# Will this change to a Trainium2 kernel pass its check?

The kernel runs 3 model parts in a row (swinl, fnetl, tinyllama) on the 8 cores of one Trainium2 chip. It is written with Tile and Bass and kept as a source tree under src/, which a build step joins into one file. The check builds it, runs it in the instruction-level simulator with the race detector on, and compares the outputs with a reference. The source before the change passes.

## The change

~~~diff
--- a/src/fnetl/rows.py
+++ b/src/fnetl/rows.py
@@ -1,4 +1,3 @@
-from src.common.gather import to_rank0
 from src.common.lanes import copy
 from src.common.types import BF16
 def send(k, name, dst, src, a, blocks, *after):
@@ -6,15 +5,13 @@
         lo, n = 64 * h + 16 * a, 16 * blocks
         out = dst[:, a : a + blocks, 512 * h : 512 * h + 512]
         k.exchange.send(f"{name}_{h}", out, src[lo : lo + n, :], *after, repeat="R (a b) f -> S (R b) a f", sizes={"a": blocks})
-def send_rank0(k, name, dst, src, blocks, *after):
-    def pieces(r):
-        out = []
-        for a in range(blocks):
-            for h in range(2):
-                lo = 64 * h + 16 * a
-                out.append((dst[16 * r : 16 * r + 16, a, 512 * h : 512 * h + 512], src[lo : lo + 16, :]))
-        return out
-    to_rank0(k, name, pieces, *after)
+def rest_pieces(k, r):
+    out = []
+    for a in range(2):
+        for h in range(2):
+            lo = 64 * h + 16 * a
+            out.append((k.t["y1g"][16 * r : 16 * r + 16, a, 512 * h : 512 * h + 512], k.t["y1r"][lo : lo + 16, :]))
+    return out
 def transpose(k, a, name, banks):
     nc, t = k.nc, k.t
     for h, lane in enumerate((k.dve, k.act)):
--- a/src/schedule.py
+++ b/src/schedule.py
@@ -1,5 +1,6 @@
 from src import stores
 from src.common import consts
+from src.common.gather import to_rank0
 from src.common.kernel import Kernel
 from src.common.types import ACT
 from src.common.warm import warm
@@ -135,19 +136,26 @@
     inputs.scale(k)
     gate_up.matmuls(k, 0, {})
     gate_up.silu(k, 0)
-    parts = lambda: fnetl_mlp.add_parts(k, (0, 1), (6, 7))
-    gate_up.matmuls(k, 1, {6: lambda: gate_up.transpose(k, 0), 9: parts, 14: lambda: rest_norm(k)})
+    gate_up.matmuls(
+        k,
+        1,
+        {
+            6: lambda: gate_up.transpose(k, 0),
+            8: lambda: fnetl_mlp.add_parts(k, (0, 1), (6, 7)),
+            10: lambda: mlp.finish(k, "d", 2, ((32, 64), (64, 80)), k.at["y0_read"]),
+            12: lambda: rest_norm(k),
+            14: lambda: rest_rows(k),
+        },
+    )
     gate_up.silu(k, 1)
-    mlp.finish(k, "d", 2, ((32, 64), (64, 80)), k.at["y0_read"])
     down.first_half(k)
-    rest_rows(k)
     gate_up.transpose(k, 1)
     down.second_half(k)
     down.finish(k)
+def rest_norm(k):
+    k.at["y1r"] = fnetl_mlp.second_norm(k, k.t["y1r"][:], 7)
 def rest_rows(k):
-    mlp.finish(k, "e", 4, ((0, 32),), k.at["y0_read"])
-    mlp.send_rest(k, k.at["y0d1"], k.at["y0e1"])
-def rest_norm(k):
-    done = fnetl_mlp.second_norm(k, k.t["y1r"][:], 7)
-    rows.send_rank0(k, "y1r", k.t["y1g"], k.t["y1r"], 2, done)
+    mlp.finish(k, "e", 6, ((0, 32),), k.at["y0_read"])
+    pieces = lambda r: mlp.rest_pieces(k, r) + rows.rest_pieces(k, r)
+    to_rank0(k, "rest", pieces, k.at["y0d1"], k.at["y0e1"], k.at["y1r"])
 
--- a/src/stores.py
+++ b/src/stores.py
@@ -1,7 +1,7 @@
 ARRIVALS = {
     "xg": ("xg0", "xg1"),
-    "y0ng": ("y0ng", "y0ng_own"),
-    "y1g": ("y1c_0", "y1c_1", "y1r", "y1r_own"),
+    "y0ng": ("rest", "rest_own"),
+    "y1g": ("y1c_0", "y1c_1", "rest", "rest_own"),
     **{f"y2g{n}": (f"y2_{n}",) for n in range(4)},
 }
 def arrivals(k):
--- a/src/swinl/mlp.py
+++ b/src/swinl/mlp.py
@@ -1,4 +1,3 @@
-from src.common.gather import to_rank0
 from src.common.lanes import copy
 from src.common.types import ACT, OP
 from src.swinl.config import BATCHES, HIDDEN_TILES
@@ -64,7 +63,6 @@
         k.at[f"y0{batch}{n}"] = done
         if batch == "c":
             k.exchange.send(f"xg{n}", t["xg"][:, :, c], t["y0"][80:128, c], done, repeat="R (a b) f -> S (R b) a f", sizes={"a": 3})
-def send_rest(k, *after):
-    rows = lambda r: [(k.t["y0ng"][16 * r : 16 * r + 16, g, :], k.t["y0"][16 * g : 16 * g + 16, :]) for g in range(5)]
-    to_rank0(k, "y0ng", rows, *after)
+def rest_pieces(k, r):
+    return [(k.t["y0ng"][16 * r : 16 * r + 16, g, :], k.t["y0"][16 * g : 16 * g + 16, :]) for g in range(5)]
 
~~~

## Review

The diff folds two rank 0 gathers, "y0ng" and "y1r", into one named "rest", and moves mlp.finish calls into hooks of gate_up.matmuls. This look starts from to_rank0 in the diff: where is it defined, who calls it, and which lines use the names y0ng, y1r, y1g, y0_read and rest?

~~~text
$ grep -rnE 'to_rank0|y0ng|y1r|y1g|y0_read|rest|ARRIVALS|arrivals|mlp\.finish|second_norm|add_parts' src
src/swinl/mlp.py:1:from src.common.gather import to_rank0
src/swinl/mlp.py:9:    blocks, arrivals = hi - lo, k.at[f"h2{batch}g"]
src/swinl/mlp.py:12:    step = 6 // len(arrivals)
src/swinl/mlp.py:14:    for i, arrived in enumerate(arrivals):
src/swinl/mlp.py:22:            if i == len(arrivals) - 1:
src/swinl/mlp.py:67:def send_rest(k, *after):
src/swinl/mlp.py:68:    rows = lambda r: [(k.t["y0ng"][16 * r : 16 * r + 16, g, :], k.t["y0"][16 * g : 16 * g + 16, :]) for g in range(5)]
src/swinl/mlp.py:69:    to_rank0(k, "y0ng", rows, *after)
src/swinl/plan.py:53:    ("y0ng", "out", 0, [128, 5, 768], BF16),
src/schedule.py:29:        k.close(done, stores.arrivals(k))
src/schedule.py:93:    mlp.finish(k, "c", 0, ((64, 128),))
src/schedule.py:118:    fnetl_mlp.add_parts(k, (2,), (0, 1))
src/schedule.py:120:    done = fnetl_mlp.second_norm(k, t["y1c"][:], 1)
src/schedule.py:121:    rows.send(k, "y1c", t["y1g"], t["y1c"], 2, 1, done)
src/schedule.py:138:    parts = lambda: fnetl_mlp.add_parts(k, (0, 1), (6, 7))
src/schedule.py:139:    gate_up.matmuls(k, 1, {6: lambda: gate_up.transpose(k, 0), 9: parts, 14: lambda: rest_norm(k)})
src/schedule.py:141:    mlp.finish(k, "d", 2, ((32, 64), (64, 80)), k.at["y0_read"])
src/schedule.py:143:    rest_rows(k)
src/schedule.py:147:def rest_rows(k):
src/schedule.py:148:    mlp.finish(k, "e", 4, ((0, 32),), k.at["y0_read"])
src/schedule.py:149:    mlp.send_rest(k, k.at["y0d1"], k.at["y0e1"])
src/schedule.py:150:def rest_norm(k):
src/schedule.py:151:    done = fnetl_mlp.second_norm(k, k.t["y1r"][:], 7)
src/schedule.py:152:    rows.send_rank0(k, "y1r", k.t["y1g"], k.t["y1r"], 2, done)
src/common/gather.py:7:def to_rank0(k, name, pieces, *after):
src/common/kernel.py:33:        rest = [self.arena.psum[:]] + [t[:] for n, t in self.t.items() if n not in early]
src/common/kernel.py:35:            done[lane.sem, lane.n] = list(rest)
src/tinyllama/down.py:44:        got, z = t[f"y2g{n}"][:], t["y1g"][:, 2, 512 * (n % 2) : 512 * (n % 2) + 512]
src/tinyllama/inputs.py:10:    z = t["y1g"][:, 2, :].rearrange("p (c k) -> p k c", k=8)
src/tinyllama/inputs.py:35:    m = k.act.mark(nc.scalar.activation(t["square"][:], t["y1g"][:, 2, :], ACT.Square, accum_out=ms[:, 0:1]))
src/fnetl/mlp.py:41:def add_parts(k, blocks, banks):
src/fnetl/mlp.py:58:def second_norm(k, out, bank):
src/fnetl/rows.py:1:from src.common.gather import to_rank0
src/fnetl/rows.py:17:    to_rank0(k, name, pieces, *after)
src/fnetl/plan.py:13:    ("y1r", "x2", 16384, [128, 512], BF16),
src/fnetl/plan.py:30:    ("y1g", "out", 13824, [128, 3, 1024], BF16),
src/fnetl/fourier.py:23:    k.at["y0_read"] = k.pe.mark(inst)
src/stores.py:1:ARRIVALS = {
src/stores.py:3:    "y0ng": ("y0ng", "y0ng_own"),
src/stores.py:4:    "y1g": ("y1c_0", "y1c_1", "y1r", "y1r_own"),
(44 lines in all)
~~~

The grep puts to_rank0 at src/common/gather.py line 7, called from src/swinl/mlp.py 69 and src/fnetl/rows.py 17. Two transfers with separate names become one. This look asks how to_rank0 builds semaphores, counts, senders and the "_own" entry from the name, and which engine issues it.

~~~text
$ cat -n src/common/gather.py | sed -n '1,50p'
1	from concourse.libnrt import ArmIdentity
2	from concourse.replica_groups import CoreAddress, get_dma_mask_from_physical, logical_to_physical_core_id
3	def route(arm):
4	    phys = logical_to_physical_core_id(arm.logical - arm.logical % 8, arm.node_id_4)
5	    to = CoreAddress.from_physical(phys)
6	    return to.pnc, to.rid, get_dma_mask_from_physical(arm.pa.phys, phys)
7	def to_rank0(k, name, pieces, *after):
8	    got, sent = k.tc.alloc_semaphore(f"{name}_got", fresh=True), k.tc.alloc_semaphore(f"{name}_sent")
9	    n, g = len(pieces(0)), k.nc.gpsimd
10	    chip = [ArmIdentity(i, n=512) for i in range(8)]
11	    total = n * sum(route(arm)[2].bit_count() for arm in chip if arm.logical % 8)
12	    k.pool.wait(*after)
13	    for arm in g.switch_core_id():
14	        rank = arm.logical % 8
15	        engines = 0
16	        if rank:
17	            pid, rid, mask = route(arm)
18	            engines = mask.bit_count()
19	            for dst, src in pieces(rank):
20	                g.remote_dma(dst, src, remote_sem=got, local_sem=sent, pid=pid, routing_id=rid, dma_engine_mask=mask)
21	            g.sem_inc(got, total)
22	        if engines < 16:
23	            g.sem_inc(sent, n * (16 - engines))
24	    k.at[name] = got, total
25	    k.sent.append((sent, 16 * n))
26	    k.at[name + "_own"] = k.sp_side.load(pieces(0), *after)
~~~

The same grep puts the mlp.finish calls at src/schedule.py lines 93, 141 and 148. This look asks in which order the calls of the schedule stand up to line 80, and where the closing of the kernel at line 29 lies.

~~~text
$ cat -n src/schedule.py | sed -n '1,80p'
1	from src import stores
2	from src.common import consts
3	from src.common.kernel import Kernel
4	from src.common.types import ACT
5	from src.common.warm import warm
6	from src.fnetl import config as fnetl_config
7	from src.fnetl import first_norm, fourier
8	from src.fnetl import loads as fnetl_loads
9	from src.fnetl import mlp as fnetl_mlp
10	from src.fnetl import plan as fnetl_plan
11	from src.fnetl import rows, tables
12	from src.swinl import attention, ln_in, ln_mid
13	from src.swinl import loads as swinl_loads
14	from src.swinl import mix, mlp, oproj
15	from src.swinl import plan as swinl_plan
16	from src.tinyllama import down, gate_up, inputs
17	from src.tinyllama import loads as tiny_loads
18	from src.tinyllama import plan as tiny_plan
19	def run(tc, ins, outs):
20	    k = Kernel(tc, ins)
21	    for plan in (consts.PLAN, swinl_plan.PLAN, fnetl_plan.PLAN, tiny_plan.PLAN):
22	        k.put(plan)
23	    done = {}
24	    with tc.tile_critical(name="stack", done=done):
25	        start(k)
26	        swinl(k)
27	        fnetl(k)
28	        tinyllama(k)
29	        k.close(done, stores.arrivals(k))
30	    stores.run(k, outs)
31	def hot(k):
32	    return k.t["w_up1"][:].rearrange("p k c -> p (k c)")[:, :512]
33	def start(k):
34	    nc, t = k.nc, k.t
35	    for loads in (swinl_loads.stream(k), fnetl_loads.stream(k), tiny_loads.stream_gate_up(k), tiny_loads.stream_down(k)):
36	        k.stream.add(loads)
37	    nc.scalar.preload_act_table(ACT.Exp)
38	    swinl_loads.small(k)
39	    k.stream.until("w_v")
40	    k.rank = nc.sync.partition_id()
41	    swinl_loads.small_late(k)
42	    consts.first(k)
43	    k.pe.wait(k.at["ident"])
44	    warm(k, 46, 7, t["ident"], 128)
45	    ln_in.normalize(k)
46	    ln_in.columns(k)
47	    warm(k, 8, 7, t["ident"], 128)
48	    consts.reversal(k)
49	    k.at["v_ones"] = k.pool.mark(nc.gpsimd.memset(t["v"][:, :, :, 32:33], 1.0))
50	    nc.gpsimd.remote_dma_hostgen_rebase()
51	    ln_in.transposed(k)
52	    k.stream.until("w_o", k.at["hT5"])
53	    fnetl_loads.small(k)
54	    tiny_loads.small(k)
55	    k.stream.until("cos_d0")
56	    consts.windows(k)
57	    k.exchange.send("x_got", t["x_got"][:], t["xw"][:], k.at["x0"], k.at["x1"], k.at["w_v"], rearrange="R (S b) h f -> S (R b) h f")
58	    fnetl_loads.tables(k)
59	    k.at["y0_zero"] = k.pool.mark(nc.gpsimd.memset(t["y0"][:], 0.0))
60	    down.pad(k)
61	def swinl(k):
62	    nc = k.nc
63	    attention.run(k)
64	    nc.scalar.preload_act_table(ACT.Gelu_apprx_tanh)
65	    k.rank_act = nc.scalar.partition_id()
66	    k.stream.until("sin_d0", k.at["mix_got2_sent"])
67	    oproj.begin(k)
68	    mix.transpose(k, 0, 7)
69	    mix.transpose(k, 1, 4)
70	    oproj.add(k, 0)
71	    mix.transpose(k, 2, 5)
72	    oproj.add(k, 1)
73	    oproj.add(k, 2)
74	    ln_in.more_columns(k)
75	    tables.spread(k, (2, 3, 5, 6))
76	    k.pe.wait(k.at["w_up1"])
77	    warm(k, 4, 7, hot(k))
78	    ln_mid.normalize(k)
79	    ln_mid.transposed(k)
80	    ln_mid.send(k, "c")
~~~

The grep of src/ lists mlp.finish as used with bank arguments 0, 2 and 4, while the diff turns 4 into 6. This look asks what src/swinl/mlp.py does with that argument, and on which engines it works.

~~~text
$ cat -n src/swinl/mlp.py | sed -n '1,69p'
1	from src.common.gather import to_rank0
2	from src.common.lanes import copy
3	from src.common.types import ACT, OP
4	from src.swinl.config import BATCHES, HIDDEN_TILES
5	from src.swinl.ln_in import col
6	def up(k, batch, banks):
7	    nc, t = k.nc, k.t
8	    lo, hi = BATCHES[batch]
9	    blocks, arrivals = hi - lo, k.at[f"h2{batch}g"]
10	    w = t["w_up1"][:].rearrange("p k (c m) -> p k m c", m=HIDDEN_TILES)
11	    k.pe.wait(k.at["w_up1"])
12	    step = 6 // len(arrivals)
13	    outs, last = [], {}
14	    for i, arrived in enumerate(arrivals):
15	        for m in range(HIDDEN_TILES):
16	            if i == 0:
17	                k.take(banks[m])
18	                outs.append(k.arena.bank(banks[m])[:, : 128 * blocks])
19	            k.pe.wait(arrived)
20	            for kt in range(step * i, step * i + step):
21	                last[m] = nc.tensor.matmul(outs[m], lhsT=w[:, kt, m, :], rhs=t[f"h2{batch}g"][:, :, kt, :], start=kt == 0, stop=kt == 5)
22	            if i == len(arrivals) - 1:
23	                gelu(k, batch, m, outs[m], k.pe.mark(last[m]), banks[m])
24	def gelu(k, batch, m, out, ready, bank):
25	    blocks = BATCHES[batch][1] - BATCHES[batch][0]
26	    k.act.wait(ready)
27	    dst = k.t["hid" + batch][:, m].rearrange("p a (r b) -> p r a b", b=16)
28	    src = out.rearrange("p (r a b) -> p r a b", a=blocks, b=16)
29	    k.at[f"hid{batch}{m}"] = k.act.mark(k.nc.scalar.activation(dst, src, ACT.Gelu_apprx_tanh, bias=col(k, "b_up", m)))
30	    k.give([k.at[f"hid{batch}{m}"]], bank)
31	def down(k, batch, banks, lanes):
32	    nc, t = k.nc, k.t
33	    k.pe.wait(k.at["w_dn1"], *(k.at[f"hid{batch}{m}"] for m in range(HIDDEN_TILES)))
34	    lo, hi = BATCHES[batch]
35	    for i in range(hi - lo):
36	        done, b0 = [], banks[i % len(banks)]
37	        k.take(b0, b0 + 1)
38	        for n, lane in enumerate(lanes):
39	            out = k.arena.bank(b0 + n)[:, :384]
40	            for m in range(HIDDEN_TILES):
41	                inst = nc.tensor.matmul(out, lhsT=t["hid" + batch][:, m, i, :], rhs=t["w_dn1"][:, m, 384 * n : 384 * n + 384], start=m == 0, stop=m == 2)
42	            lane.wait(k.pe.mark(inst))
43	            done.append(copy(k, lane, t["part" + batch][:, i, 384 * n : 384 * n + 384], out))
44	            k.give([done[n]], b0 + n)
45	        k.at[f"part{batch}{i}"] = done
46	def send(k, batch, i, *after):
47	    dst, src = (k.t[name + batch][:, i, :] for name in ("red", "part"))
48	    k.exchange.send(f"red{batch}{i}", dst, src, k.at[f"part{batch}{i}"], *after, rearrange="R (S b) f -> S (R b) f")
49	def finish(k, batch, b0, rows, *after):
50	    nc, t = k.nc, k.t
51	    lo, hi = BATCHES[batch]
52	    k.take(b0, b0 + 1)
53	    for n in range(2):
54	        c, out = slice(384 * n, 384 * n + 384), k.arena.bank(b0 + n)[:, :384]
55	        nc.tensor.matmul(out, lhsT=t["ones"][:], rhs=t["b_dn1"][:, c], start=True, stop=False)
56	        for g in range(lo, hi):
57	            k.pe.wait(k.at[f"red{batch}{g - lo}"])
58	            at = 128 - 16 * g
59	            inst = nc.tensor.matmul(out, lhsT=t["wsel"][:, at : at + 128], rhs=t["red" + batch][:, g - lo, c], start=False, stop=g == hi - 1)
60	        k.dve.wait(k.pe.mark(inst), k.at["x1s1"], *after)
61	        for r0, r1 in rows:
62	            done = k.dve.mark(nc.vector.tensor_tensor(out=t["y0"][r0:r1, c], in0=out[r0:r1, :], in1=t["x1"][r0:r1, c], op=OP.add))
63	        k.give([done], b0 + n)
64	        k.at[f"y0{batch}{n}"] = done
65	        if batch == "c":
66	            k.exchange.send(f"xg{n}", t["xg"][:, :, c], t["y0"][80:128, c], done, repeat="R (a b) f -> S (R b) a f", sizes={"a": 3})
67	def send_rest(k, *after):
68	    rows = lambda r: [(k.t["y0ng"][16 * r : 16 * r + 16, g, :], k.t["y0"][16 * g : 16 * g + 16, :]) for g in range(5)]
69	    to_rank0(k, "y0ng", rows, *after)
~~~

In src/common/gather.py, line 8 allocates semaphores named name_got and name_sent, line 11 sets total to the piece count times the engine counts summed over ranks 1 to 7, and line 26 adds name_own. Line 29 of src/schedule.py passes stores.arrivals to k.close. Does k.close key the done dictionary so that "rest" can guard two tiles at once?

~~~text
$ cat -n src/common/kernel.py | sed -n '1,75p'
1	from src.common.arena import Arena
2	from src.common.exchange import Exchange
3	from src.common.lanes import Lane
4	from src.common.stream import Side, Stream
5	class Kernel:
6	    def __init__(self, tc, ins):
7	        self.tc, self.nc, self.ins = tc, tc.nc, ins
8	        nc = tc.nc
9	        self.pe, self.act, self.dve = Lane(tc, nc.tensor, "pe"), Lane(tc, nc.scalar, "act"), Lane(tc, nc.vector, "dve")
10	        self.pool, self.sp = Lane(tc, nc.gpsimd, "pool"), Lane(tc, nc.sync, "sp")
11	        self.arena = Arena(nc)
12	        self.t, self.at, self.sent = {}, {}, []
13	        self.bank_free = {b: () for b in range(8)}
14	        self.stream, self.exchange = Stream(self), Exchange(self)
15	        self.act_side, self.pool_side, self.sp_side = Side(self, self.act, "aside"), Side(self, self.pool, "pside"), Side(self, self.sp, "sside")
16	    def put(self, plan):
17	        for name, zone, offset, shape, dtype in plan:
18	            self.t[name] = self.arena.put(name, zone, offset, shape, dtype)
19	    def take(self, *banks):
20	        for b in banks:
21	            self.pe.wait(*self.bank_free[b])
22	    def give(self, marks, *banks):
23	        for b in banks:
24	            self.bank_free[b] = tuple(marks)
25	    def close(self, done, early):
26	        for sem, n in self.sent:
27	            self.pool.wait((sem, n))
28	        self.pool.mark(self.nc.gpsimd.memset(self.t["tiny"][:, 2:3], 0.0))
29	        early = dict(early)
30	        for name in list(early):
31	            for other in self.arena.aliases(name):
32	                early.setdefault(other, early[name])
33	        rest = [self.arena.psum[:]] + [t[:] for n, t in self.t.items() if n not in early]
34	        for lane in (self.pe, self.act, self.dve, self.pool):
35	            done[lane.sem, lane.n] = list(rest)
36	        for name, marks in early.items():
37	            for sem, n in marks:
38	                done.setdefault((sem, n), []).append(self.t[name][:])
~~~

The diff makes mlp.finish run on banks 2 and 3 (hook 10) and 6 and 7 (hook 14) inside gate_up.matmuls, where src/swinl/mlp.py line 52 takes the two banks. Which banks does gate_up.matmuls hold at hooks 8 to 14, and on which engine do its hooks stand?

~~~text
$ cat -n src/tinyllama/gate_up.py | sed -n '1,60p'
1	from src.common.types import ACT, BF16, OP
2	from src.tinyllama.config import CHUNKS
3	from src.tinyllama.inputs import ORDER
4	BANKS = ((0, 1), (4, 5))
5	def matmuls(k, c, between):
6	    nc, t = k.nc, k.t
7	    lo, hi = CHUNKS[c]
8	    k.take(*BANKS[c])
9	    for i, kt in enumerate(ORDER):
10	        k.pe.wait(k.at[f"hT3_{kt}"], k.at[f"w_gate{kt // 4}"], k.at[f"w_up3{kt // 4}"])
11	        for b, w in zip(BANKS[c], ("w_gate", "w_up3")):
12	            inst = nc.tensor.matmul(k.arena.bank(b)[:, : hi - lo], lhsT=t["hT3"][:, kt, :], rhs=t[w][:, kt, lo:hi], start=i == 0, stop=i == 15)
13	        if i in between:
14	            between[i]()
15	    k.at[f"gu{c}"] = k.pe.mark(inst)
16	def silu(k, c):
17	    nc, t = k.nc, k.t
18	    lo, hi = CHUNKS[c]
19	    g, u = (k.arena.bank(b)[:, : hi - lo] for b in BANKS[c])
20	    th, gated = t["th"][:, lo:hi], t["gated"][:, lo:hi]
21	    k.act.wait(k.at[f"gu{c}"], k.at["rms"])
22	    k.dve.wait(k.act.mark(nc.scalar.activation(th, g, ACT.Tanh, scale=t["ms"][:, 3:4])))
23	    k.dve.then(nc.vector.scalar_tensor_tensor(out=gated, in0=th, scalar=1.0, in1=g, op0=OP.add, op1=OP.mult))
24	    k.at[f"hid3_{c}"] = k.dve.mark(nc.vector.scalar_tensor_tensor(out=t["hid3"][:, lo:hi], in0=u, scalar=t["ms"][:, 4:5], in1=gated, op0=OP.mult, op1=OP.mult))
25	    k.give([k.at[f"hid3_{c}"]], *BANKS[c])
26	def transpose(k, c):
27	    nc, t = k.nc, k.t
28	    lo, hi = CHUNKS[c]
29	    b = 2 + c
30	    k.take(b)
31	    k.pe.wait(k.at[f"hid3_{c}"])
32	    pt = k.arena.bank(b, dtype=BF16)[:, :384].rearrange("p (k c) -> p k c", c=128)
33	    for j in range(3):
34	        at = lo + 128 * j
35	        w = min(128, hi - at)
36	        inst = nc.tensor.transpose(pt[:w, j, :], t["hid3"][:, at : at + w], t["ident"][:])
37	    k.act.wait(k.pe.mark(inst))
38	    if c == 0:
39	        done = k.act.mark(nc.scalar.copy(t["hidT3"][:, :3, :], pt))
40	    else:
41	        nc.scalar.copy(t["hidT3"][:, 3:5, :], pt[:, :2, :])
42	        done = k.act.mark(nc.scalar.copy(t["hidT3"][:64, 5, :], pt[:64, 2, :]))
43	    k.at[f"hidT3_{c}"] = done
44	    k.give([done], b)
~~~

The diff changes ARRIVALS in src/stores.py so that "y0ng" and "y1g" both name "rest" and "rest_own". What does arrivals(k) return for a semaphore that is named under two tiles, and what do the stores wait for?

~~~text
$ cat -n src/stores.py | sed -n '1,50p'
1	ARRIVALS = {
2	    "xg": ("xg0", "xg1"),
3	    "y0ng": ("y0ng", "y0ng_own"),
4	    "y1g": ("y1c_0", "y1c_1", "y1r", "y1r_own"),
5	    **{f"y2g{n}": (f"y2_{n}",) for n in range(4)},
6	}
7	def arrivals(k):
8	    return {name: [k.at[m] for m in marks] for name, marks in ARRIVALS.items()}
9	def run(k, outs):
10	    t, (y0, y1, y2) = k.t, outs
11	    for out, rows in (
12	        (y0[640:, :].rearrange("(g p) c -> p g c", p=128), t["xg"][:]),
13	        (y1.rearrange("(a p) c -> p a c", p=128), t["y1g"][:]),
14	        (y0[:640, :].rearrange("(g p) c -> p g c", p=128), t["y0ng"][:]),
15	    ):
16	        k.nc.sync.dma_start(out=out, in_=rows, cond=k.rank == 0)
17	    for n in range(4):
18	        queue, rank = ((k.nc.sync, k.rank), (k.nc.scalar, k.rank_act))[n % 2]
19	        queue.dma_start(out=y2[:, 512 * n : 512 * n + 512], in_=t[f"y2g{n}"][32:, :], cond=rank == 0)
~~~

Lines 36 to 38 of src/common/kernel.py append each tile of early under the (sem, n) keys of its marks, so "rest" keeps y0ng and y1g. Open hazards: reuse of the y1r and y0 bytes before the later send, banks 2, 3, 6 and 7, sem counts, sp and pool order. From the call sites at lines 93 to 152 of src/schedule.py: which calls precede and follow the moved ones?

~~~text
$ cat -n src/schedule.py | sed -n '81,153p'
81	    consts.pairs(k, fnetl_config.EPS)
82	    fnetl_loads.bias_row(k, k.at["x1_1"])
83	    ln_mid.send(k, "d", k.at["h2cg"])
84	    k.stream.until("sin_d1", k.at["h2cg"])
85	    tables.transpose(k)
86	    warm(k, 15, 1, hot(k))
87	    mlp.up(k, "c", (4, 5, 6))
88	    mlp.down(k, "c", (0, 2, 4), (k.dve, k.act))
89	    for i in range(3):
90	        mlp.send(k, "c", i)
91	    mlp.up(k, "d", (6, 7, 2))
92	    k.dve.wait(k.at["y0_zero"])
93	    mlp.finish(k, "c", 0, ((64, 128),))
94	    k.stream.until("w_gate0", k.at["xg1_sent"])
95	def fnetl(k):
96	    t = k.t
97	    fourier.residual(k)
98	    mlp.down(k, "d", (6, 2), (k.act, k.act))
99	    fourier.positions(k, 0, 5, k.dve)
100	    fourier.positions(k, 1, 6, k.act)
101	    ln_mid.send(k, "e", k.at["xg1"])
102	    fourier.channels(k)
103	    first_norm.run(k)
104	    warm(k, 4, 7, hot(k))
105	    mlp.up(k, "e", (6, 7, 0))
106	    first_norm.send(k, 2, 1)
107	    k.stream.until("w_gate2", k.at["x1g2_1_sent"])
108	    warm(k, 6, 7, hot(k))
109	    rows.transpose(k, 2, "x1g2", (2, 3))
110	    first_norm.send(k, 0, 2, k.at["x1g2_1"])
111	    warm(k, 3, 7, hot(k))
112	    fnetl_mlp.up(k, 2, 3, (0, 1, 6, 5))
113	    fnetl_mlp.down(k, 2, 2, 4, (k.dve, k.act))
114	    k.stream.until("w_up33", k.at["red2_2_sent"])
115	    mlp.down(k, "e", (6, 2), (k.act, k.act))
116	    for a in range(2):
117	        rows.transpose(k, a, "x1g0", (2, 3))
118	    fnetl_mlp.add_parts(k, (2,), (0, 1))
119	    warm(k, 6, 7, hot(k))
120	    done = fnetl_mlp.second_norm(k, t["y1c"][:], 1)
121	    rows.send(k, "y1c", t["y1g"], t["y1c"], 2, 1, done)
122	    k.stream.until("w_dn3_2", k.at["y1c_1_sent"], k.at["xT1_1"], *(k.at[f"redc{i}_sent"] for i in range(3)))
123	    fnetl_mlp.up(k, 0, 2, (6, 7))
124	    for a in range(2):
125	        fnetl_mlp.down(k, a, 0, (6, 2)[a], (k.act, k.act))
126	        fnetl_mlp.send(k, a, k.at["y1c_1"])
127	    for batch, n in (("d", 3), ("e", 2)):
128	        for i in range(n):
129	            mlp.send(k, batch, i)
130	    k.stream.until("w_dn3_3", *(k.at[f"rede{i}_sent"] for i in range(2)))
131	def tinyllama(k):
132	    inputs.gain(k)
133	    inputs.transposed(k)
134	    warm(k, 3, 6, hot(k))
135	    inputs.scale(k)
136	    gate_up.matmuls(k, 0, {})
137	    gate_up.silu(k, 0)
138	    parts = lambda: fnetl_mlp.add_parts(k, (0, 1), (6, 7))
139	    gate_up.matmuls(k, 1, {6: lambda: gate_up.transpose(k, 0), 9: parts, 14: lambda: rest_norm(k)})
140	    gate_up.silu(k, 1)
141	    mlp.finish(k, "d", 2, ((32, 64), (64, 80)), k.at["y0_read"])
142	    down.first_half(k)
143	    rest_rows(k)
144	    gate_up.transpose(k, 1)
145	    down.second_half(k)
146	    down.finish(k)
147	def rest_rows(k):
148	    mlp.finish(k, "e", 4, ((0, 32),), k.at["y0_read"])
149	    mlp.send_rest(k, k.at["y0d1"], k.at["y0e1"])
150	def rest_norm(k):
151	    done = fnetl_mlp.second_norm(k, k.t["y1r"][:], 7)
152	    rows.send_rank0(k, "y1r", k.t["y1g"], k.t["y1r"], 2, done)
~~~

Lines 139 to 152 show the y0ng copy stood behind first_half and the y1r copy in hook 14, inside rest_norm; both now stand at hook 14, y0ng earlier, y1r behind finish e. Plan lines in the earlier grep place y0ng in zone "out" at 0 and y1r in "x2" at 16384. Which tiles share those zones, and where does the source define zones and the Side class?

~~~text
$ grep -rnE '"(out|x2)"|class Side|ZONES|def (load|put|aliases|zone|wait|mark|then)\(|\("(y0|y1|part2|red2|part0|part1|red0|red1|partd|parte|redd|rede)", "' src
src/swinl/plan.py:34:    ("x1", "x2", 0, [128, 768], F32),
src/swinl/plan.py:35:    ("xn2", "x2", 3072, [128, 768], BF16),
src/swinl/plan.py:36:    ("y0", "x2", 4608, [128, 768], BF16),
src/swinl/plan.py:37:    ("h2c", "x2", 6144, [128, 6, 48], BF16),
src/swinl/plan.py:38:    ("h2d", "x2", 6720, [128, 6, 48], BF16),
src/swinl/plan.py:39:    ("h2e", "x2", 7296, [128, 6, 32], BF16),
src/swinl/plan.py:46:    ("parte", "w_l3", 65792, [128, 2, 768], BF16),
src/swinl/plan.py:49:    ("partd", "w_in", 6912, [128, 3, 768], BF16),
src/swinl/plan.py:50:    ("redd", "w_in", 11520, [128, 3, 768], BF16),
src/swinl/plan.py:51:    ("rede", "w_in", 16128, [128, 2, 768], BF16),
src/swinl/plan.py:52:    ("xg", "x2", 7680, [128, 3, 768], BF16),
src/swinl/plan.py:53:    ("y0ng", "out", 0, [128, 5, 768], BF16),
src/common/arena.py:2:ZONES = {
src/common/arena.py:10:    "out": 25600,
src/common/arena.py:11:    "x2": 17760,
src/common/arena.py:16:        total = sum(ZONES.values())
src/common/arena.py:19:        for zone, size in ZONES.items():
src/common/arena.py:24:    def put(self, name, zone, offset, shape, dtype):
src/common/arena.py:28:        assert offset % 32 == 0 and offset + size <= ZONES[zone], (name, offset, size)
src/common/arena.py:32:    def aliases(self, name):
src/common/stream.py:33:class Side:
src/common/stream.py:36:    def load(self, parts, *after):
src/common/lanes.py:4:    def mark(self, inst):
src/common/lanes.py:8:    def wait(self, *marks):
src/common/lanes.py:17:    def then(self, inst):
src/common/kernel.py:16:    def put(self, plan):
src/tinyllama/plan.py:18:    *((f"y2g{n}", "out", 19968 + 1024 * n, [128, 512], BF16) for n in range(4)),
src/build.py:158:def load(name):
src/fnetl/plan.py:9:    ("g_a0", "x2", 12288, [128, 512], BF16),
src/fnetl/plan.py:10:    ("b_a0", "x2", 13312, [128, 512], BF16),
src/fnetl/plan.py:11:    ("g_b0", "x2", 14336, [128, 512], BF16),
src/fnetl/plan.py:12:    ("b_b0", "x2", 15360, [128, 512], BF16),
src/fnetl/plan.py:13:    ("y1r", "x2", 16384, [128, 512], BF16),
src/fnetl/plan.py:28:    ("part2", "w_dft", 9216, [128, 3, 1024], BF16),
src/fnetl/plan.py:29:    ("red2", "out", 7680, [128, 3, 1024], BF16),
src/fnetl/plan.py:30:    ("y1g", "out", 13824, [128, 3, 1024], BF16),
~~~

The plan lines close the byte hazard: y0ng ends at 7680 where red2 begins, y1g spans 13824 to 19968 before y2g, and y0 and y1r share no x2 bytes. Line 26 of src/common/gather.py loads nine pieces through sp_side. How does Side in src/common/stream.py count a load of nine pieces, and what else increments that semaphore?

~~~text
$ cat -n src/common/stream.py | sed -n '1,60p'
1	RING = 3
2	HEAD = 8
3	PIECE = 4096
4	class Stream:
5	    def __init__(self, k):
6	        self.k, self.n, self.queue = k, 0, []
7	        self.ring = [k.tc.alloc_semaphore(f"load_{i}") for i in range(RING + HEAD)]
8	    def add(self, loads):
9	        for name, dst, src in loads:
10	            rows = dst.shape[1] if len(dst.shape) == 3 else 1
11	            step = rows
12	            while step > 1 and 2 * step * dst.shape[-1] > PIECE:
13	                step = -(-step // 2)
14	            for lo in range(0, rows, step):
15	                hi = min(lo + step, rows)
16	                part = (dst, src) if rows == 1 else (dst[:, lo:hi, :], src[:, lo:hi, :])
17	                self.queue.append((name if hi == rows else None, *part))
18	    def until(self, last, *after):
19	        k = self.k
20	        k.sp.wait(*after)
21	        while True:
22	            name, dst, src = self.queue.pop(0)
23	            i, turn = (RING + self.n, 0) if self.n < HEAD else ((self.n - HEAD) % RING, (self.n - HEAD) // RING)
24	            self.n += 1
25	            if turn:
26	                k.sp.wait((self.ring[i], 16 * turn))
27	            k.nc.sync.dma_start(out=dst, in_=src).then_inc(self.ring[i], 16)
28	            self.pieces = getattr(self, "pieces", []) + [(self.ring[i], 16 * (turn + 1))]
29	            if name:
30	                k.at[name], self.pieces = self.pieces, []
31	            if name == last:
32	                return
33	class Side:
34	    def __init__(self, k, lane, name):
35	        self.k, self.lane, self.name, self.n = k, lane, name, 0
36	    def load(self, parts, *after):
37	        sem = self.k.tc.alloc_semaphore(f"{self.name}_{self.n}")
38	        self.n += 1
39	        self.lane.wait(*after)
40	        for dst, src in parts:
41	            self.lane.e.dma_start(out=dst, in_=src).then_inc(sem, 16)
42	        return sem, 16 * len(parts)
~~~

Lines 36 to 42 of src/common/stream.py give each load a semaphore of its own with 16 per piece, so the nine-piece count has no other incrementer there. Banks stay open: finish "e" now takes 6 and 7 after add_parts and second_norm. From those calls at src/schedule.py lines 138 and 151: what does src/fnetl/mlp.py take, give and return?

~~~text
$ cat -n src/fnetl/mlp.py | sed -n '34,90p'
34	        k.give([done[n]], b0 + n)
35	    k.at[f"part2_{a}"] = done
36	    if a == 2:
37	        send(k, a)
38	def send(k, a, *after):
39	    t = k.t
40	    k.exchange.send(f"red2_{a}", t["red2"][:, a, :], t["part2"][:, a, :], k.at[f"part2_{a}"], *after, rearrange="R (S b) f -> S (R b) f")
41	def add_parts(k, blocks, banks):
42	    nc, t = k.nc, k.t
43	    b, b_stats = banks
44	    k.take(b)
45	    v = k.arena.bank(b)
46	    k.pe.wait(k.at["b_dn2"])
47	    for h in range(2):
48	        nc.tensor.matmul(v[64 * h : 64 * h + 64, :], lhsT=t["ones"][:, :64], rhs=t["b_dn2"][:, 512 * h : 512 * h + 512], start=True, stop=False, skip_group_check=True)
49	    for a in blocks:
50	        k.pe.wait(k.at[f"red2_{a}"])
51	        for h in range(2):
52	            at = 128 - 16 * a
53	            inst = nc.tensor.matmul(v[64 * h : 64 * h + 64, :], lhsT=t["wsel"][:, at : at + 64], rhs=t["red2"][:, a, 512 * h : 512 * h + 512], start=False, stop=a == blocks[-1], skip_group_check=True)
54	    k.dve.wait(k.pe.mark(inst), k.at["x1f"])
55	    m = k.dve.then(nc.vector.tensor_tensor(out=t["t1"][:], in0=v, in1=t["x1f"][:], op=OP.add))
56	    k.give([m], b)
57	    norm.half_stats(k, t["t1"][:], b_stats, m)
58	def second_norm(k, out, bank):
59	    return norm.apply(k, out, k.t["t1"][:], "g_b0", "b_b0", norm.join(k, bank))
~~~

Lines 41 to 59 of src/fnetl/mlp.py take and give bank 6, but leave bank 7 to norm.half_stats and norm.join, whose take and give are not shown. Finish "e" on 7 depends on them. In src/fnetl, where do half_stats, join and apply take, read and give the stats bank, and what does apply return?

~~~text
$ grep -rnE 'def (half_stats|join|apply)|stats|k\.(take|give)\(|bank\(b|bank\)|return|import norm' src/fnetl
src/fnetl/norm.py:1:from src.common import norm
src/fnetl/norm.py:3:def half_stats(k, v, bank, *after):
src/fnetl/norm.py:5:    k.take(bank)
src/fnetl/norm.py:7:    nc.tensor.matmul(k.arena.bank(bank)[:, :3], lhsT=t["ones_f"][:], rhs=t["eps_row"][:, :3], start=True, stop=False)
src/fnetl/norm.py:9:    k.dve.then(nc.vector.bn_stats(out=t["st3"][:], in_=v))
src/fnetl/norm.py:10:    k.at["half_stats"] = k.dve.mark(nc.vector.bn_aggr(out=t["mv3"][:, 1:3], in_=t["st3"][:]))
src/fnetl/norm.py:11:def join(k, bank):
src/fnetl/norm.py:12:    nc, t, mv, out = k.nc, k.t, k.t["mv3"], k.arena.bank(bank)
src/fnetl/norm.py:13:    k.pe.wait(k.at["half_stats"])
src/fnetl/norm.py:19:    k.give([m], bank)
src/fnetl/norm.py:20:    return norm.rsqrt(k, mv[:, 3:4], mv[:, 7:8], m)
src/fnetl/norm.py:21:def apply(k, out, v, gain, bias, rstd):
src/fnetl/norm.py:25:    return k.dve.mark(nc.vector.scalar_tensor_tensor(out=out, in0=t["t1"][:], scalar=t["mv3"][:, 3:4], in1=t[bias][:], op0=OP.mult, op1=OP.add))
src/fnetl/tables.py:5:    k.take(7)
src/fnetl/tables.py:15:    k.give([k.at["tT"]], 7)
src/fnetl/tables.py:20:        k.take(b)
src/fnetl/tables.py:21:        out = k.arena.bank(b)
src/fnetl/tables.py:26:        k.give([k.at[name]], b)
src/fnetl/mlp.py:3:from src.fnetl import norm
src/fnetl/mlp.py:11:        k.take(b)
src/fnetl/mlp.py:12:        out = k.arena.bank(b)[:, : 128 * (hi - lo)]
src/fnetl/mlp.py:18:        k.give([k.at[f"hid2_{lo}_{m}"]], b)
src/fnetl/mlp.py:21:    k.take(b0, b0 + 1)
src/fnetl/mlp.py:27:            inst = nc.tensor.matmul(k.arena.bank(b0 + n), lhsT=t["hid2"][:, m, a, :], rhs=t["w_dn2"][:, m, 512 * n : 512 * n + 512], start=m == 0, stop=m == 3)
src/fnetl/mlp.py:33:        done.append(copy(k, lane, t["part2"][:, a, 512 * n : 512 * n + 512], k.arena.bank(b0 + n)))
src/fnetl/mlp.py:34:        k.give([done[n]], b0 + n)
src/fnetl/mlp.py:43:    b, b_stats = banks
src/fnetl/mlp.py:44:    k.take(b)
src/fnetl/mlp.py:45:    v = k.arena.bank(b)
src/fnetl/mlp.py:56:    k.give([m], b)
src/fnetl/mlp.py:57:    norm.half_stats(k, t["t1"][:], b_stats, m)
src/fnetl/mlp.py:58:def second_norm(k, out, bank):
src/fnetl/mlp.py:59:    return norm.apply(k, out, k.t["t1"][:], "g_b0", "b_b0", norm.join(k, bank))
src/fnetl/rows.py:16:        return out
src/fnetl/rows.py:21:        k.take(banks[h])
src/fnetl/rows.py:23:        pt = k.arena.bank(banks[h], dtype=BF16)[:, :512].rearrange("p (c r) -> p c r", r=128)
src/fnetl/rows.py:29:        k.give([k.at[f"xT{a}_{h}"]], banks[h])
src/fnetl/loads.py:11:    return out + [("w_dn2", t["w_dn2"][:], runs(ins["fnetl_w_m0down"]))]
src/fnetl/first_norm.py:2:from src.fnetl import norm, rows
src/fnetl/first_norm.py:7:    norm.half_stats(k, v, 5, k.at["fourier"])
(45 lines in all)
~~~

Lines 5 and 19 of src/fnetl/norm.py show that half_stats takes the bank and join gives it, and apply returns one DVE mark at line 25. Finish "e" therefore takes bank 7 only after that give. Still open: any upper limit on the nine-piece got total, the waits in Lane, and the lines of down. Does the check accept the changed kernel?

## Verdict

1. The change merges the y0ng and y1r gathers into "rest", and issues finish "d", finish "e" and the gather at hooks 10 and 14.
2. Arrival: kernel.py 36-38 appends tiles per (sem, n), so y0ng and y1g both hang on rest and rest_own. gather.py 9-25 derives the counts from the nine pieces; Side.load (stream.py 37-42) allocates a semaphore per load.
3. Sources: the pool and sp waits include y0d1, y0e1 and the mark returned by apply (norm.py 25). In-order DVE likely covers y0d0 and y0e0.
4. Bytes: y0ng ends at 7680, where red2 begins; y1g is 13824-19968, before y2g; y0 (4608-6144) and y1r (16384-17408) overlap no printed x2 tile. Earlier or later copies meet no other tile there.
5. Banks: matmuls(1) holds 4 and 5; finish "d" takes 2 and 3 after transpose 0 gives 2 (gate_up.py 44). add_parts gives 6 (mlp.py 56); half_stats takes 7 and join gives it (norm.py 5, 19) before finish "e" takes both.
6. Order: redd and rede are sent at schedule.py 127-129, before tinyllama, so the new PE waits follow their producers; a cycle is unlikely.
7. Weightiest risk, open: a limit on the larger got total, and the unread Lane, Exchange and down lines. Nothing read shows a failure; likely passes.

Forecast: passes.

## The check

~~~text
tile_stack_swinl_fnetl_tinyllama.py: 39 modules, 1391 lines
Relative error of output 0 in the simulator: 4.185e-03
Relative error of output 1 in the simulator: 5.133e-03
Relative error of output 2 in the simulator: 6.572e-03
1 passed
~~~

## What the pass rests on

The check answered that the changed kernel is accepted: 1 passed, with relative errors of 4.185e-03, 5.133e-03 and 6.572e-03. In the diff, the merged gather waits for y0d1, y0e1 and y1r, and finish "e" is the last DVE producer of the three in emission order. Does the kernel fail when k.at["y0e1"] alone is taken from that wait?

The y0e1 mark orders the vector writes of y0 rows 0 to 31 (src/swinl/mlp.py line 62, finish "e") before the DMAs of the merged gather that read those rows: remote_dma behind the pool wait and the own-row load behind the sp wait. The marks y0d1 and y1r come from earlier vector instructions, so they do not cover these writes. Without y0e1 the gather may read y0 rows 0 to 31 while finish "e" writes them, a data race.

~~~diff
--- a/src/schedule.py
+++ b/src/schedule.py
@@ -157,5 +157,5 @@
 def rest_rows(k):
     mlp.finish(k, "e", 6, ((0, 32),), k.at["y0_read"])
     pieces = lambda r: mlp.rest_pieces(k, r) + rows.rest_pieces(k, r)
-    to_rank0(k, "rest", pieces, k.at["y0d1"], k.at["y0e1"], k.at["y1r"])
+    to_rank0(k, "rest", pieces, k.at["y0d1"], k.at["y1r"])
 
~~~

The build should succeed and the simulator should stop with a RaceCondition on y0 between a vector write of finish "e" and a DMA read of the rest gather, from the pool or the sp queue.

~~~text
tile_stack_swinl_fnetl_tinyllama.py: 39 modules, 1391 lines
E   concourse.bass_interp.WorkerRaceCondition: Worker process crashed during simulation: 1 (exit code 1), 2 (exit code 1), 3 (exit code 1), 4 (exit code 1), 5 (exit code 1), 6 (exit code 1), 8 (exit code 1)
E   Worker 1 raised bass_rust.RaceCondition: Single-core race (core 0)
E   WRITE(timed_kernel/y0_139) without proper synchronization with prior op READ(timed_kernel/y0_139) that updates sside_4 to 16, but this WRITE only waited on sside_4 >= 0. The prior op is SDMA packets on HWDGE queue of SP (qSPDynamicHW) engines 0,1,2,3,4,5,6,7,8,9,10,11,12,13,14,15 (#61 on engine 0).
E   Prior Instruction I-7169 :  SP DMACopy wait:S[dve_lane]>=105 out=[dt.bfloat16@timed_kernel/y0ng_156_set:[[3840, 16], [1, 768]]] in=[dt.bfloat16@timed_kernel/y0_139_set:[[768, 16], [1, 768]]] queue=qSPDynamicHW mode=Copy oob_is_err=True cce_op=AluOpType.bypass single_packet=False ant_dge_precooked=False  update:S[sside_4]+=16 layer=timed_kernel
E   Current Instruction I-1846 : DVE TensorTensor wait:S[pe_lane]>=110 out=[dt.bfloat16@timed_kernel/y0_139_set:[[768, 32], [1, 384]]] in=[dt.float32@arena_psum_set+3072:[[4096, 32], [1, 384]], dt.float32@timed_kernel/x1_137_set:[[768, 32], [1, 384]]] op=AluOpType.add  update:S[dve_lane]++1 layer=timed_kernel
E   Prior READ AP: PhysicalAccessPattern(ap=[[768, 16], [1, 768]], offset=0, dtype=dt.bfloat16, dynamic_ap_info=None, memref='timed_kernel/y0_139', memsetref='timed_kernel/y0_139_set', shape_register=None, bass_ap=None)
E   Current WRITE AP: PhysicalAccessPattern(ap=[[768, 32], [1, 384]], offset=0, dtype=dt.bfloat16, dynamic_ap_info=None, memref='timed_kernel/y0_139', memsetref='timed_kernel/y0_139_set', shape_register=None, bass_ap=None)
E   Shadow view of prior READ:1504
E   Shadow view of current WRITE:1528
E   Prior Instruction Traceback:
E     File "test_sim_stack_swinl_fnetl_tinyllama.py", line 1161, in test_tile_stack_swinl_fnetl_tinyllama
E       _rtest()
E     File "test_sim_stack_swinl_fnetl_tinyllama.py", line 867, in test_tile_stack_swinl_fnetl_tinyllama
E       _ret = tile_stack_swinl_fnetl_tinyllama_kernel(tc, ins, outs)
E     File "src/main.py:6, in tile_stack_swinl_fnetl_tinyllama_kernel
E       schedule__run(tc, ins, outs)
E     File "src/schedule.py:29, in schedule__run
E       schedule__tinyllama(k)
E     File "src/schedule.py:139, in schedule__tinyllama
E       tinyllama_gate_up__matmuls(
E     File "src/tinyllama/gate_up.py:14, in tinyllama_gate_up__matmuls
E       between[i]()
E     File "src/schedule.py:147, in <lambda>
E     File "src/schedule.py:160, in schedule__rest_rows
E       common_gather__to_rank0(k, "rest", pieces, k.at["y0d1"], k.at["y1r"])
E     File "src/common/gather.py:26, in common_gather__to_rank0
E       k.at[name + "_own"] = k.sp_side.load(pieces(0), *after)
E     File "src/common/stream.py:41, in load
E       self.lane.e.dma_start(out=dst, in_=src).then_inc(sem, 16)
E   Current Instruction Traceback:
E     File "test_sim_stack_swinl_fnetl_tinyllama.py", line 1161, in test_tile_stack_swinl_fnetl_tinyllama
E       _rtest()
E     File "test_sim_stack_swinl_fnetl_tinyllama.py", line 867, in test_tile_stack_swinl_fnetl_tinyllama
E       _ret = tile_stack_swinl_fnetl_tinyllama_kernel(tc, ins, outs)
E     File "src/main.py:6, in tile_stack_swinl_fnetl_tinyllama_kernel
E       schedule__run(tc, ins, outs)
E     File "src/schedule.py:29, in schedule__run
E       schedule__tinyllama(k)
E     File "src/schedule.py:139, in schedule__tinyllama
E       tinyllama_gate_up__matmuls(
...
E     File "src/swinl/mlp.py:61, in swinl_mlp__finish
E       done = k.dve.mark(nc.vector.tensor_tensor(out=t["y0"][r0:r1, c], in0=out[r0:r1, :], in1=t["x1"][r0:r1, c], op=common_types__OP.add))
E   caused by RuntimeError: in instruction I-1846: OpDebugInfo(OpDebugInfoData { op_name: None, tensorizer_id: None, filename: Some("tile_stack_swinl_fnetl_tinyllama.py"), lineno: Some(939), bass_funcname: Some("swinl_mlp__finish"), kernel_name: Some("test_tile_stack_swinl_fnetl_tinyllama:timed_kernel"), 
E   (The other workers' errors are in this exception's `raised`, and on stderr.)
1 failed
~~~

## Why

The merged gather in src/schedule.py reads y0 and y1r and waits on y0d1, y0e1 and y1r. The y0e1 mark stands on the last vector write of y0 rows 0 to 31 by finish "e" (src/swinl/mlp.py), and to_rank0 passes it to the pool wait and to the sp_side load (src/common/gather.py lines 12 and 26). The changed kernel passed; with y0e1 alone removed, a RaceCondition on core 0 named the SP DMACopy reading y0, which waited on dve_lane at 105, and the DVE TensorTensor writing it. The printed message does not name the remote_dma path, and the runs do not isolate the banks, the semaphore counts or the shared arrivals. In these runs, the gather's own-row copy of y0 rows written by finish "e" held with a wait on y0e1 and raced without it.

Read before the verdict: src/common/gather.py:1-50, src/schedule.py:1-80, src/swinl/mlp.py:1-69, src/common/kernel.py:1-75, src/tinyllama/gate_up.py:1-60, src/stores.py:1-50, src/schedule.py:81-153, src/common/stream.py:1-60, src/fnetl/mlp.py:34-90.
